# Will this change to a Trainium2 kernel pass its check?

The kernel runs 3 model parts in a row (electra, cnx2, lstm) on the 8 cores of one Trainium2 chip. It is written with Tile and Bass and kept as a source tree under src/, which a build step joins into one file. The check builds it, runs it in the instruction-level simulator with the race detector on, and compares the outputs with a reference. The source before the change passes.

## The change

~~~diff
--- a/src/lstm/chunks.py
+++ b/src/lstm/chunks.py
@@ -6,9 +6,13 @@
         self.piece = self.rows // 8
         self.start = first * BATCH
     def parts(self, kit):
-        return kit.tile(f"part_in{self.q % 2}")[0 : self.rows, :]
+        return kit.tile(f"part_in{LANDING[self.q]}")[0 : self.rows, :]
+    @property
+    def narrow(self):
+        return self.rows == BATCH
     def tile(self, kit, name):
         return kit.tile(f"{name}{self.q}")
-CHUNKS = [Chunk(q, first, steps) for q, (first, steps) in enumerate(((0, 4), (4, 4), (8, 3), (11, 1)))]
+CHUNKS = [Chunk(q, first, steps) for q, (first, steps) in enumerate(((0, 4), (4, 4), (8, 2), (10, 1), (11, 1)))]
+LANDING = (0, 1, 0, 2, 1)
 PIECES = sorted({c.piece for c in CHUNKS})
 
--- a/src/lstm/config.py
+++ b/src/lstm/config.py
@@ -8,6 +8,7 @@
 TRAIL = 544
 FILL = 3
 KH = HID // 128
+THIRDS = 3
 EPS = 1e-5
 def state_column(k):
     return 32 + 64 * k if k < 8 else 64 + 128 * (k - 8)
--- a/src/lstm/load.py
+++ b/src/lstm/load.py
@@ -1,6 +1,6 @@
 from src.common.columns import Columns
 from src.common.kit import P, rows
-from src.lstm.config import CELLS, DIM, GROUP, GROUPS, K
+from src.lstm.config import CELLS, DIM, GROUP, GROUPS, K, THIRDS
 def vectors(kit):
     cols = Columns(kit, "l")
     cols.add("b_mup", kit.ins["lstm_b_mup"])
@@ -27,13 +27,17 @@
     return gate_matrix(kit, "w_back", gates, by_state)
 def projection(kit):
     return [("sp", kit.l_w_o, by_state(kit.l_w_o[:], kit.ins["lstm_w_o"]))]
-def up(kit):
+def feed_forward(kit):
     one = kit.ins["lstm_w_mup"].rearrange("(r c) n -> c r n", c=CELLS)
     two = one[P:CELLS, :, :].rearrange("p (j h) n -> h p j n", h=2)
-    return [("sp", kit.w_mup, [(kit.w_mup[:, 0:8, :], one[0:P]), (kit.w_mup[0:GROUP, 8:K, :], two[0]), (kit.w_mup[GROUP:P, 8:K, :], two[1])])]
-def down(kit, k):
-    return [("sp", kit.w_mdown, [(kit.w_mdown[:, k, :], kit.ins["lstm_w_mdown"][k * P : (k + 1) * P, :])])]
+    up = [(kit.w_mup[:, 4 * i : 4 * i + 4, :], one[0:P, 4 * i : 4 * i + 4, :]) for i in range(2)]
+    up += [(kit.w_mup[i * GROUP : (i + 1) * GROUP, 8:K, :], two[i]) for i in range(2)]
+    down = [(kit.w_mdown[:, k, :], kit.ins["lstm_w_mdown"][k * P : (k + 1) * P, :]) for k in range(3)]
+    return [("sp", kit.w_mup, [part]) for part in up] + [("sp", kit.w_mdown, [part]) for part in down]
 def residual(kit, c):
     src, dst = kit.y1_d[c.start : c.start + c.rows, :].rearrange("p (r c) -> p r c", c=CELLS)[:, rows(kit.pid % 4, 1), :], c.tile(kit, "x_cols")
-    return [("sp", dst, [(dst[:], src)])]
+    if not c.narrow:
+        return [("sp", dst, [(dst[0 : c.rows, :], src)])]
+    n = CELLS // THIRDS
+    return [("sp", dst, [(dst[j * c.rows : (j + 1) * c.rows, 0:n], src[:, :, j * n : (j + 1) * n]) for j in range(THIRDS)])]
 
--- a/src/lstm/mlp.py
+++ b/src/lstm/mlp.py
@@ -1,5 +1,5 @@
 from src.common.kit import ACT, F32, P
-from src.lstm.config import BATCH, DIM, K, KH
+from src.lstm.config import BATCH, DIM, K, KH, THIRDS
 WIDTH = 512
 def up(kit, psum, c):
     nc, h, hid = kit.nc, c.tile(kit, "hT_in"), c.tile(kit, "m_hid")
@@ -10,7 +10,7 @@
             nc.tensor.matmul(out, lhsT=kit.w_mup[:, k, m * P : (m + 1) * P], rhs=h[:, :, k, :], start=k == 0, stop=k == K - 1)
         nc.scalar.activation(hid[:, m, :], ps[:, 0 : c.rows], ACT.Relu, bias=kit.l_col("b_mup", m), scale=1.0)
 def down(kit, psum, ex, c):
-    (narrow if c.rows == BATCH else wide)(kit, psum, ex, c)
+    (narrow if c.narrow else wide)(kit, psum, ex, c)
 def wide(kit, psum, ex, c):
     nc, hid, part = kit.nc, c.tile(kit, "m_hid"), c.tile(kit, "part_out")
     for n in range(DIM // WIDTH):
@@ -22,13 +22,14 @@
     ex.scatter((c.parts(kit), part[0 : c.rows, :], "R (S i) c -> S (R i) c", dict(i=c.piece)))
 def narrow(kit, psum, ex, c):
     nc, hid, part = kit.nc, c.tile(kit, "m_hid"), c.tile(kit, "part_out")
-    thirds, half = DIM // WIDTH, WIDTH // 2
-    ps = psum.tile([P, 512], F32, name="mdown_ps", tag="one")
-    for k in range(KH):
-        for n in range(thirds):
-            nc.tensor.matmul(ps[n * BATCH : (n + 1) * BATCH, :], lhsT=hid[:, k, :], rhs=kit.w_mdown[:, k, n * WIDTH : (n + 1) * WIDTH], start=k == 0, stop=k == KH - 1)
-    rows = slice(0, thirds * BATCH)
-    nc.scalar.copy(part[rows, 0:half], ps[rows, 0:half])
-    nc.vector.tensor_copy(part[rows, half:WIDTH], ps[rows, half:])
-    ex.scatter((c.parts(kit), part[rows, 0:WIDTH], "R (n S i) c -> S (R i) (n c)", dict(n=thirds, i=c.piece)))
+    rows, half = slice(0, THIRDS * BATCH), WIDTH // 2
+    for i in range(2):
+        ps = psum.tile([P, 512], F32, name="mdown_ps", tag="one")
+        for k in range(KH):
+            for n in range(THIRDS):
+                lo = n * WIDTH + i * half
+                nc.tensor.matmul(ps[n * BATCH : (n + 1) * BATCH, 0:half], lhsT=hid[:, k, :], rhs=kit.w_mdown[:, k, lo : lo + half], start=k == 0, stop=k == KH - 1)
+        copy = nc.scalar.copy if i else nc.vector.tensor_copy
+        copy(part[rows, i * half : (i + 1) * half], ps[rows, 0:half])
+    ex.scatter((c.parts(kit), part[rows, 0:WIDTH], "R (n S i) c -> S (R i) (n c)", dict(n=THIRDS, i=c.piece)))
 
--- a/src/lstm/norm.py
+++ b/src/lstm/norm.py
@@ -1,8 +1,8 @@
 from src.common.kit import ALU, BF, F32, P
 from src.lstm.config import CELLS, EPS, GROUP
-def run(kit, work, psum, ex, c):
+def run(kit, work, psum, c):
     nc, v, vectors, n = kit.nc, c.tile(kit, "o_in"), kit.tile(f"vectors{c.piece}"), c.rows
-    tile = lambda name, m, dtype=F32: work.tile([P, m], dtype, name=name)[0:n, :]
+    tile = lambda name, m: work.tile([P, m], F32, name=name)[0:n, :]
     six, mv, both, var = tile("n_stats", 6), tile("n_mv", 2), tile("n_both", 2), tile("n_var", 1)
     nc.vector.bn_stats(six, v[:])
     nc.vector.bn_aggr(mv, six)
@@ -13,13 +13,12 @@
     nc.vector.scalar_tensor_tensor(var, both[:, 0:1], both[:, 0:1], both[:, 1:2], ALU.mult, ALU.subtract)
     nc.vector.tensor_scalar(var, var, -1.0, EPS, ALU.mult, ALU.add)
     nc.gpsimd.tensor_tensor(var, var, kit.minus_half[0:n, :], ALU.pow)
-    mid, h = tile("n_mid", CELLS), tile("n_h", CELLS, BF)
+    mid, h = tile("n_mid", CELLS), c.tile(kit, "normed")[:]
     nc.vector.scalar_tensor_tensor(mid, v[:], both[:, 0:1], vectors[:, 0, :], ALU.subtract, ALU.mult)
     nc.vector.scalar_tensor_tensor(h, mid, var, vectors[:, 1, :], ALU.mult, ALU.add)
-    turned(kit, psum, ex, c, h)
     nc.vector.tensor_tensor(c.tile(kit, "base")[:], v[:], vectors[:, 2, :], ALU.add)
-def turned(kit, psum, ex, c, h):
-    nc, n, out = kit.nc, c.rows, c.tile(kit, "hT_out")
+def turned(kit, psum, ex, c):
+    nc, n, h, out = kit.nc, c.rows, c.tile(kit, "normed"), c.tile(kit, "hT_out")
     ident = kit.ident[0:n, 0:n]
     ps = psum.tile([P, 1024], BF, name="turn_ps", tag="one")
     nc.tensor.transpose(ps[:, 0:n], h[:, 0:P], ident)
--- a/src/lstm/pipeline.py
+++ b/src/lstm/pipeline.py
@@ -3,13 +3,14 @@
 from src.lstm.chunks import CHUNKS
 from src.lstm.config import FILL, STEPS
 GAPS = {
-    0: [("fill", 1, 0), ("load", 0)], 1: [("fill", 1, 1), ("load", 1)], 2: [("fill", 2, 0), ("load", 2)], 3: [("fill", 2, 1), ("old", 1, 0)],
-    4: [("project", 0), ("old", 1, 1)], 5: [("fill", 3, 0), ("norm", 0), ("old", 0, 0)], 6: [("fill", 3, 1), ("old", 0, 1)], 7: [("up", 0)], 8: [("project", 1)],
-    9: [("down", 0), ("norm", 1)], 10: [("total", 0), ("up", 1)], 11: [("store", 0), ("project", 2), ("down", 1)],
+    0: [("fill", 1, 0), ("load", 0)], 1: [("fill", 1, 1), ("load", 1)], 2: [("fill", 2, 0), ("load", 2)], 3: [("fill", 2, 1), ("load", 3)],
+    4: [("project", 0), ("load", 4)], 5: [("fill", 3, 0), ("norm", 0), ("load", 5)], 6: [("turn", 0), ("fill", 3, 1), ("load", 6)],
+    7: [("up", 0), ("old", 1, 0)], 8: [("project", 1), ("old", 1, 1)], 9: [("down", 0), ("norm", 1), ("old", 0, 0)],
+    10: [("turn", 1), ("project", 2), ("total", 0), ("old", 0, 1)], 11: [("up", 1), ("project", 3), ("norm", 2)],
 }
 TAIL = [
-    ("project", 3), ("norm", 2), ("total", 1), ("norm", 3), ("up", 2), ("down", 2), ("up", 3), ("down", 3),
-    ("store", 1), ("total", 2), ("total", 3), ("store", 2), ("store", 3),
+    ("turn", 2), ("down", 1), ("norm", 3), ("project", 4), ("store", 0), ("turn", 3), ("up", 2), ("total", 1), ("norm", 4), ("down", 2), ("up", 3),
+    ("down", 3), ("store", 1), ("turn", 4), ("total", 2), ("total", 3), ("store", 2), ("up", 4), ("down", 4), ("total", 4), ("store", 3), ("store", 4),
 ]
 class Pipeline:
     def __init__(self, kit, work, psum, ex, stream):
@@ -24,13 +25,15 @@
         rows = out.shape[0] // 2
         self.stream.hold(self.kit.trail[0:1, self.done - 1, 32:48])
         self.kit.store(out[half * rows : (half + 1) * rows, :], src[half * rows : (half + 1) * rows, :])
-    def load(self, k):
+    def load(self, i):
         self.stream.hold(self.kit.trail[0:1, self.done - 1, 32:48])
-        self.stream.run(load.down(self.kit, k))
+        self.stream.run([load.feed_forward(self.kit)[i]])
     def project(self, q):
         project.run(self.kit, self.psum, self.ex, CHUNKS[q])
     def norm(self, q):
-        norm.run(self.kit, self.work, self.psum, self.ex, CHUNKS[q])
+        norm.run(self.kit, self.work, self.psum, CHUNKS[q])
+    def turn(self, q):
+        norm.turned(self.kit, self.psum, self.ex, CHUNKS[q])
     def up(self, q):
         mlp.up(self.kit, self.psum, CHUNKS[q])
     def down(self, q):
--- a/src/lstm/plan.py
+++ b/src/lstm/plan.py
@@ -1,6 +1,6 @@
 from src.common.arena import Buffer
 from src.common.kit import BF, F32, P
-from src.lstm.chunks import CHUNKS, PIECES
+from src.lstm.chunks import CHUNKS, LANDING, PIECES
 from src.lstm.config import BATCH, CELLS, DIM, GATES, HID, K, KH, STEPS, TRAIL, WIDE
 def buffers():
     out = [
@@ -27,12 +27,13 @@
             Buffer(f"spread{n}", [8 * n, 15 * n], BF, "conv1", "tail"),
             Buffer(f"mean{n}", [8 * n, 8 * n], F32, "conv1", "tail"),
         ]
-    out += [Buffer(f"part_in{i}", [P, DIM], BF, "start", "tail") for i in range(2)]
+    out += [Buffer(f"part_in{i}", [P, DIM], BF, "start", "tail") for i in set(LANDING)]
     for c in CHUNKS:
         q = c.q
         out += [
-            Buffer(f"x_cols{q}", [c.rows, CELLS], BF, "drive", "tail"),
-            Buffer(f"o_out{q}", [c.rows, CELLS], F32, "steps", "tail"),
+            Buffer(f"x_cols{q}", [P, CELLS], BF, "drive", "tail"),
+            Buffer(f"o_out{q}", [P, CELLS], F32, "steps", "tail"),
+            Buffer(f"normed{q}", [c.rows, CELLS], BF, "steps", "tail"),
             Buffer(f"o_in{q}", [c.rows, CELLS], F32, "start", "tail"),
             Buffer(f"base{q}", [c.rows, CELLS], F32, "steps", "tail"),
             Buffer(f"y2_{q}", [c.rows, CELLS], BF, "steps", "tail"),
--- a/src/lstm/project.py
+++ b/src/lstm/project.py
@@ -1,15 +1,32 @@
 from src.common.kit import ALU, F32, P
-from src.lstm.config import BATCH, CELLS, K, state_column
+from src.lstm.config import BATCH, CELLS, K, THIRDS, state_column
 def run(kit, psum, ex, c):
-    nc, out = kit.nc, c.tile(kit, "o_out")
+    (narrow if c.narrow else wide)(kit, psum, ex, c)
+def state(kit, step, k):
+    col = state_column(k)
+    return kit.trail[:, step, col : col + BATCH]
+def wide(kit, psum, ex, c):
+    out = c.tile(kit, "o_out")[0 : c.rows, :]
     ps = psum.tile([P, 512], F32, name="proj_ps", tag="one")
     rows = [ps[st * BATCH : (st + 1) * BATCH, 0:CELLS] for st in range(c.steps)]
     for st in range(c.steps):
-        nc.tensor.matmul(rows[st], lhsT=kit.ones_row[:, 0:BATCH], rhs=kit.l_b_o[:], start=True, stop=False)
+        kit.nc.tensor.matmul(rows[st], lhsT=kit.ones_row[:, 0:BATCH], rhs=kit.l_b_o[:], start=True, stop=False)
     for k in range(K):
         for st in range(c.steps):
-            col = state_column(k)
-            nc.tensor.matmul(rows[st], lhsT=kit.trail[:, c.first + st, col : col + BATCH], rhs=kit.l_w_o[:, k, :], start=False, stop=k == K - 1)
-    nc.vector.tensor_tensor(out[:], ps[0 : c.rows, 0:CELLS], c.tile(kit, "x_cols")[:], ALU.add)
-    ex.scatter((c.tile(kit, "o_in")[:], out[:], "R (S i) c -> S (R i) c", dict(i=c.piece)))
+            kit.nc.tensor.matmul(rows[st], lhsT=state(kit, c.first + st, k), rhs=kit.l_w_o[:, k, :], start=False, stop=k == K - 1)
+    kit.nc.vector.tensor_tensor(out, ps[0 : c.rows, 0:CELLS], c.tile(kit, "x_cols")[0 : c.rows, :], ALU.add)
+    ex.scatter((c.tile(kit, "o_in")[:], out, "R (S i) c -> S (R i) c", dict(i=c.piece)))
+def narrow(kit, psum, ex, c):
+    n = CELLS // THIRDS
+    part, cols = slice(0, THIRDS * BATCH), [slice(j * n, (j + 1) * n) for j in range(THIRDS)]
+    out, x = c.tile(kit, "o_out")[part, 0:n], c.tile(kit, "x_cols")[part, 0:n]
+    ps = psum.tile([P, 512], F32, name="proj_ps", tag="one")
+    rows = [ps[j * BATCH : (j + 1) * BATCH, 0:n] for j in range(THIRDS)]
+    for j in range(THIRDS):
+        kit.nc.tensor.matmul(rows[j], lhsT=kit.ones_row[:, 0:BATCH], rhs=kit.l_b_o[:, cols[j]], start=True, stop=False)
+    for k in range(K):
+        for j in range(THIRDS):
+            kit.nc.tensor.matmul(rows[j], lhsT=state(kit, c.first, k), rhs=kit.l_w_o[:, k, cols[j]], start=False, stop=k == K - 1)
+    kit.nc.vector.tensor_tensor(out, ps[part, 0:n], x, ALU.add)
+    ex.scatter((c.tile(kit, "o_in")[:], out, "R (n S i) c -> S (R i) (n c)", dict(n=THIRDS, i=c.piece)))
 
--- a/src/schedule.py
+++ b/src/schedule.py
@@ -12,19 +12,19 @@
 from src.lstm import load as lstm_load, plan as lstm_plan, start, tables
 from src.electra.config import HEAD, OWN
 from src.lstm import gates
-from src.lstm.chunks import CHUNKS, PIECES
+from src.lstm.chunks import CHUNKS, LANDING, PIECES
 from src.lstm.config import DIM, KIN, TRAIL
 from src.lstm.pipeline import Pipeline
 ENGINES = {getattr(mybir.EngineType, x) for x in ("PE", "Activation", "DVE", "Pool", "SP")}
 def run(tc, ins, outs):
     kit = Kit(tc, ins, outs)
-    ex = Exchange(kit, 44)
+    ex = Exchange(kit, 48)
     with tc.tile_pool(name="arena", bufs=1) as pool, tc.tile_pool(name="work", bufs=2) as work, tc.tile_pool(name="banks", bufs=1, space=bass.MemoryType.PSUM) as banks:
         kit.sb = Arena(pool, consts.buffers() + electra_plan.buffers() + cnx2_plan.buffers() + lstm_plan.buffers())
         psum = Banks(banks)
         zone.lay_out(kit, heads=HEAD, own=OWN, blocks=KD * MAIN, width=KD * WINDOW, trail=TRAIL)
         ex.landing("zone", "size_in0", "size_in1", "y1T_in")
-        ex.landing("part_in0", "part_in1", *[f"{name}{c.q}" for c in CHUNKS for name in ("o_in", "hT_in")])
+        ex.landing(*[f"part_in{i}" for i in set(LANDING)], *[f"{name}{c.q}" for c in CHUNKS for name in ("o_in", "hT_in")])
         ex.landing_in_dram("y0_d", [640, 512], BF)
         ex.landing_in_dram("y1_d", [384, 768], BF)
         for c in CHUNKS[:-1]:
@@ -50,7 +50,7 @@
     psum.use(one=[0, 1, 2, 3, 4, 5, 6])
     mix.send(kit, ex)
     stream.hold(kit.mix_in[0:1, 0, 0:16])
-    stream.run(electra_load.last(kit) + cnx2_load.first(kit) + own + lstm_load.back(kit, 2, 3) + lstm_load.drive(kit, 0))
+    stream.run(electra_load.last(kit) + cnx2_load.first(kit) + own + lstm_load.back(kit, 2, 3))
     for c in columns[1:]:
         c.turn(psum)
     taps.build(kit, 0, range(3))
@@ -82,7 +82,7 @@
         warm.spin(kit, psum, 6)
         up.run(kit, work, psum, b)
         stream.hold(kit.tile(f"hid{b}")[0:1, 0, 0:16])
-        stream.run(lstm_load.projection(kit) + lstm_load.up(kit) if b else lstm_load.drive(kit, 1, 2))
+        stream.run(lstm_load.drive(kit, 3) + lstm_load.projection(kit) if b else lstm_load.drive(kit, 0, 1))
         down.partial(kit, work, psum, ex, b)
         if b == 0:
             taps.build(kit, 1, range(3, 5))
@@ -100,7 +100,7 @@
                 cnx2_out.turned(kit, ex, half)
         if b == 0:
             stream.hold(kit.u1[0:1, 5, 0:16])
-            stream.run(lstm_load.drive(kit, 3) + cnx2_load.rest(kit))
+            stream.run(cnx2_load.rest(kit) + lstm_load.drive(kit, 2))
     cnx2_out.rows(kit, psum, ex)
 def third_layer(kit, ex, work, psum, stream):
     psum.use(gates_a=[0, 1], gates_b=[2, 3], one=[4, 5, 6])
~~~

## Review

The change splits the third LSTM chunk in two, moves loads and adds turn steps. How does src/schedule.py order the stages, the stream calls and the landings?

~~~text
$ cat -n src/schedule.py | sed -n '1,80p'
1	from concourse import bass, mybir
2	from src.common import consts, warm, zone
3	from src.common.arena import Arena
4	from src.common.exchange import Exchange
5	from src.common.kit import BF, Kit
6	from src.common.psum import Banks
7	from src.common.stream import Stream
8	from src.electra import attention, ffn, load as electra_load, mix, out as electra_out, plan as electra_plan, qkv
9	from src.cnx2 import down, enter, load as cnx2_load, out as cnx2_out, plan as cnx2_plan, taps, up
10	from src.cnx2.config import BLOCKS, HALO, HALVES, KD, MAIN, WINDOW
11	from src.cnx2.conv import Conv, send
12	from src.lstm import load as lstm_load, plan as lstm_plan, start, tables
13	from src.electra.config import HEAD, OWN
14	from src.lstm import gates
15	from src.lstm.chunks import CHUNKS, PIECES
16	from src.lstm.config import DIM, KIN, TRAIL
17	from src.lstm.pipeline import Pipeline
18	ENGINES = {getattr(mybir.EngineType, x) for x in ("PE", "Activation", "DVE", "Pool", "SP")}
19	def run(tc, ins, outs):
20	    kit = Kit(tc, ins, outs)
21	    ex = Exchange(kit, 44)
22	    with tc.tile_pool(name="arena", bufs=1) as pool, tc.tile_pool(name="work", bufs=2) as work, tc.tile_pool(name="banks", bufs=1, space=bass.MemoryType.PSUM) as banks:
23	        kit.sb = Arena(pool, consts.buffers() + electra_plan.buffers() + cnx2_plan.buffers() + lstm_plan.buffers())
24	        psum = Banks(banks)
25	        zone.lay_out(kit, heads=HEAD, own=OWN, blocks=KD * MAIN, width=KD * WINDOW, trail=TRAIL)
26	        ex.landing("zone", "size_in0", "size_in1", "y1T_in")
27	        ex.landing("part_in0", "part_in1", *[f"{name}{c.q}" for c in CHUNKS for name in ("o_in", "hT_in")])
28	        ex.landing_in_dram("y0_d", [640, 512], BF)
29	        ex.landing_in_dram("y1_d", [384, 768], BF)
30	        for c in CHUNKS[:-1]:
31	            ex.landing_in_dram(f"y2_d{c.q}", [c.rows, DIM], BF)
32	        with ex.open(), tc.manual_schedule(engines=ENGINES):
33	            stream = Stream(kit)
34	            first_layer(kit, ex, work, psum, stream)
35	            second_layer(kit, ex, work, psum, stream)
36	            third_layer(kit, ex, work, psum, stream)
37	def first_layer(kit, ex, work, psum, stream):
38	    stream.run(electra_load.first(kit))
39	    consts.build(kit)
40	    psum.use(one=[0, 1, 2, 3, 4, 5, 6])
41	    warm.spin(kit, psum, 8)
42	    columns = [electra_load.vectors(kit), cnx2_load.vectors(kit), lstm_load.vectors(kit)]
43	    stream.run(columns[0].loads("act"))
44	    everyones, own = lstm_load.small(kit)
45	    stream.run(columns[1].loads("pool") + columns[2].loads("pool"))
46	    stream.run(electra_load.own_rows(kit) + electra_load.rest(kit) + cnx2_load.gains(kit) + everyones + lstm_load.back(kit, 0, 1))
47	    qkv.run(kit, psum)
48	    psum.use(two=[0, 2], mix=[4], low=[6], high=[7])
49	    attention.run(kit, work, psum)
50	    psum.use(one=[0, 1, 2, 3, 4, 5, 6])
51	    mix.send(kit, ex)
52	    stream.hold(kit.mix_in[0:1, 0, 0:16])
53	    stream.run(electra_load.last(kit) + cnx2_load.first(kit) + own + lstm_load.back(kit, 2, 3) + lstm_load.drive(kit, 0))
54	    for c in columns[1:]:
55	        c.turn(psum)
56	    taps.build(kit, 0, range(3))
57	    warm.spin(kit, psum, 6)
58	    mix.run(kit, work, psum)
59	    ffn.up(kit, psum)
60	    taps.build(kit, 0, range(3, 6))
61	    ffn.down(kit, work, psum)
62	    electra_out.send(kit, ex)
63	def second_layer(kit, ex, work, psum, stream):
64	    nc = kit.nc
65	    psum.use(one=[0, 1, 2], sum=[3, 6], two=[4], small=[6])
66	    enter.run(kit, psum)
67	    conv = Conv(kit, psum, 0)
68	    for half in HALVES:
69	        conv.run(half)
70	    for b in range(BLOCKS):
71	        send(kit, work, psum, ex, b, conv)
72	        if b == 0:
73	            enter.residual(kit, 0, kit.taken0, 0, WINDOW, masked=True)
74	            taps.build(kit, 1, range(2))
75	            taps.build(kit, 1, range(2, 3), nc.scalar)
76	        else:
77	            down.keep_full(kit, 0, totals)
78	            enter.residual(kit, 1, [kit.x1_full[:, a, :] for a in range(KD)], HALO, MAIN)
79	            for n in PIECES:
80	                tables.build(kit, work, psum, n)
~~~

Where does src/lstm/plan.py place the buffers that load, norm and project touch, and over which phases?

~~~text
$ cat -n src/lstm/plan.py | sed -n '1,44p'
1	from src.common.arena import Buffer
2	from src.common.kit import BF, F32, P
3	from src.lstm.chunks import CHUNKS, PIECES
4	from src.lstm.config import BATCH, CELLS, DIM, GATES, HID, K, KH, STEPS, TRAIL, WIDE
5	def buffers():
6	    out = [
7	        Buffer("l_rows", [P, P], BF, "start", "mix"),
8	        Buffer("l_cols", [P, P], F32, "start", "tail"),
9	        Buffer("w_back", [P, K, GATES], BF, "start", "steps"),
10	        Buffer("w_in", [P, K, GATES], BF, "start", "steps"),
11	        Buffer("b_in", [1, GATES], BF, "start", "steps"),
12	        Buffer("h0", [BATCH, DIM], BF, "start", "drive"),
13	        Buffer("c0", [BATCH, CELLS], BF, "start", "drive"),
14	        Buffer("h0T", [P, K, BATCH], BF, "start", "steps"),
15	        Buffer("cell", [P, WIDE], F32, "start", "steps"),
16	        Buffer("zone", [P, STEPS * TRAIL], BF, "start", "tail"),
17	        Buffer("l_w_o", [P, K, CELLS], BF, "enter", "tail"),
18	        Buffer("l_b_o", [1, CELLS], BF, "start", "tail"),
19	        Buffer("w_mup", [P, K, HID], BF, "enter", "tail"),
20	        Buffer("w_mdown", [P, KH, DIM], BF, "enter", "tail"),
21	        Buffer("norm8", [8, 3, CELLS], BF, "start", "conv1"),
22	    ]
23	    for n in PIECES:
24	        out += [
25	            Buffer(f"pick{n}", [8, 8 * n], BF, "conv1", "conv1"),
26	            Buffer(f"vectors{n}", [8 * n, 3, CELLS], BF, "conv1", "tail"),
27	            Buffer(f"spread{n}", [8 * n, 15 * n], BF, "conv1", "tail"),
28	            Buffer(f"mean{n}", [8 * n, 8 * n], F32, "conv1", "tail"),
29	        ]
30	    out += [Buffer(f"part_in{i}", [P, DIM], BF, "start", "tail") for i in range(2)]
31	    for c in CHUNKS:
32	        q = c.q
33	        out += [
34	            Buffer(f"x_cols{q}", [c.rows, CELLS], BF, "drive", "tail"),
35	            Buffer(f"o_out{q}", [c.rows, CELLS], F32, "steps", "tail"),
36	            Buffer(f"o_in{q}", [c.rows, CELLS], F32, "start", "tail"),
37	            Buffer(f"base{q}", [c.rows, CELLS], F32, "steps", "tail"),
38	            Buffer(f"y2_{q}", [c.rows, CELLS], BF, "steps", "tail"),
39	            Buffer(f"hT_out{q}", [P, K, c.piece], BF, "steps", "tail"),
40	            Buffer(f"hT_in{q}", [P, 8, K, c.piece], BF, "start", "tail"),
41	            Buffer(f"m_hid{q}", [P, KH, c.rows], BF, "steps", "tail"),
42	            Buffer(f"part_out{q}", [P, DIM], BF, "steps", "tail"),
43	        ]
44	    return out
~~~

How does src/common/arena.py turn the phase names of a buffer into byte offsets and which overlaps does it allow?

~~~text
$ cat -n src/common/arena.py | sed -n '1,45p'
1	from concourse import mybir
2	STAGES = (
3	    "start", "qkv", "attend", "mix", "ffn", "enter", "conv0", "up0", "down0", "conv1", "up1", "down1", "leave", "drive", "steps", "tail",
4	)
5	ALIGN = 32
6	CAPACITY = 176 * 1024
7	class Buffer:
8	    def __init__(self, name, shape, dtype, born, dies):
9	        self.name, self.shape, self.dtype = name, list(shape), dtype
10	        self.born, self.dies = STAGES.index(born), STAGES.index(dies)
11	        size = mybir.dt.size(dtype)
12	        for d in shape[1:]:
13	            size *= d
14	        self.size, self.offset = -(-size // ALIGN) * ALIGN, None
15	def place(buffers):
16	    placed = []
17	    for b in buffers:
18	        at = 0
19	        for other in sorted(placed, key=lambda o: o.offset):
20	            together = other.born <= b.dies and b.born <= other.dies
21	            if together and at < other.offset + other.size and other.offset < at + b.size:
22	                at = other.offset + other.size
23	        b.offset = at
24	        placed.append(b)
25	    return max(b.offset + b.size for b in buffers)
26	def assign(buffers):
27	    life = lambda b: b.dies - b.born
28	    orders = (lambda b: -b.size, lambda b: -life(b) * b.size, lambda b: (-life(b), -b.size), lambda b: (b.born, -b.size), lambda b: (-b.dies, -b.size))
29	    keys = [lambda b, key=key: (life(b) < len(STAGES) - 1, key(b)) for key in orders]
30	    best = min(keys, key=lambda key: place(sorted(buffers, key=key)))
31	    top = place(sorted(buffers, key=best))
32	    need = max(sum(b.size for b in buffers if b.born <= s <= b.dies) for s in range(len(STAGES)))
33	    assert top <= CAPACITY, f"the arena needs {top} bytes a partition, {need} at the fullest stage"
34	    return top
35	class Arena:
36	    def __init__(self, pool, plans):
37	        self.pool, self.tiles = pool, {}
38	        self.plan = {b.name: b for b in plans}
39	        assert len(self.plan) == len(plans), "a name is planned twice"
40	        self.top = assign(plans)
41	    def __getitem__(self, name):
42	        if name not in self.tiles:
43	            b = self.plan[name]
44	            self.tiles[name] = self.pool.tile(b.shape, b.dtype, name=name, offset=b.offset)
45	        return self.tiles[name]
~~~

Lines 21 to 31 of src/schedule.py create Exchange with 44 and register the landings. What does the number passed to Exchange in src/common/exchange.py limit, and how are arrivals counted and waited for?

~~~text
$ cat -n src/common/exchange.py | sed -n '1,25p'
1	from contextlib import contextmanager
2	from src.common.kit import CORES
3	GROUP = [list(range(CORES))]
4	class Exchange:
5	    def __init__(self, kit, sems):
6	        self.kit, self.count, self.landings, self.cc = kit, sems, [], None
7	    def landing(self, *names):
8	        self.landings += [self.kit.sb[name] for name in names]
9	    def landing_in_dram(self, name, shape, dtype):
10	        self.kit.t[name] = self.kit.nc.dram_tensor(name, shape, dtype)[:, :]
11	        self.landings.append(self.kit.t[name])
12	    @contextmanager
13	    def open(self):
14	        with self.kit.tc.collective(replica_groups=GROUP, shared_outs=[x[:] for x in self.landings], sems=self.count) as cc:
15	            self.cc, self.free = cc, list(cc.sems)
16	            yield
17	    def _send(self, parts, form):
18	        sem, total = self.free.pop(0), 0
19	        for out, src, pattern, *sizes in parts:
20	            total += self.cc.remote_dma_broadcast_einops(out, src, remote_sem=sem, sizes=sizes[0] if sizes else None, **{form: pattern})
21	        self.cc.wait_inc(sem, total, acquire=[part[0] for part in parts])
22	    def gather(self, *parts):
23	        self._send(parts, "repeat")
24	    def scatter(self, *parts):
25	        self._send(parts, "rearrange")
~~~

How does src/lstm/pipeline.py interleave the gaps with the steps?

~~~text
$ cat -n src/lstm/pipeline.py | sed -n '1,53p'
1	from src.common import warm
2	from src.lstm import gates, leave, load, mlp, norm, project, step
3	from src.lstm.chunks import CHUNKS
4	from src.lstm.config import FILL, STEPS
5	GAPS = {
6	    0: [("fill", 1, 0), ("load", 0)], 1: [("fill", 1, 1), ("load", 1)], 2: [("fill", 2, 0), ("load", 2)], 3: [("fill", 2, 1), ("old", 1, 0)],
7	    4: [("project", 0), ("old", 1, 1)], 5: [("fill", 3, 0), ("norm", 0), ("old", 0, 0)], 6: [("fill", 3, 1), ("old", 0, 1)], 7: [("up", 0)], 8: [("project", 1)],
8	    9: [("down", 0), ("norm", 1)], 10: [("total", 0), ("up", 1)], 11: [("store", 0), ("project", 2), ("down", 1)],
9	}
10	TAIL = [
11	    ("project", 3), ("norm", 2), ("total", 1), ("norm", 3), ("up", 2), ("down", 2), ("up", 3), ("down", 3),
12	    ("store", 1), ("total", 2), ("total", 3), ("store", 2), ("store", 3),
13	]
14	class Pipeline:
15	    def __init__(self, kit, work, psum, ex, stream):
16	        self.kit, self.work, self.psum, self.ex, self.stream = kit, work, psum, ex, stream
17	        self.gates, self.done = {}, 0
18	    def fill(self, q, g):
19	        if q not in self.gates:
20	            self.gates[q] = gates.open_fill(self.psum)
21	        gates.fill(self.kit, self.gates[q], q, g)
22	    def old(self, i, half):
23	        out, src = self.kit.outs[i], (self.kit.y0_d, self.kit.y1_d)[i]
24	        rows = out.shape[0] // 2
25	        self.stream.hold(self.kit.trail[0:1, self.done - 1, 32:48])
26	        self.kit.store(out[half * rows : (half + 1) * rows, :], src[half * rows : (half + 1) * rows, :])
27	    def load(self, k):
28	        self.stream.hold(self.kit.trail[0:1, self.done - 1, 32:48])
29	        self.stream.run(load.down(self.kit, k))
30	    def project(self, q):
31	        project.run(self.kit, self.psum, self.ex, CHUNKS[q])
32	    def norm(self, q):
33	        norm.run(self.kit, self.work, self.psum, self.ex, CHUNKS[q])
34	    def up(self, q):
35	        mlp.up(self.kit, self.psum, CHUNKS[q])
36	    def down(self, q):
37	        mlp.down(self.kit, self.psum, self.ex, CHUNKS[q])
38	    def total(self, q):
39	        leave.total(self.kit, self.psum, self.ex, CHUNKS[q])
40	    def store(self, q):
41	        leave.store(self.kit, CHUNKS[q])
42	    def run(self):
43	        warm.spin(self.kit, self.psum, 10)
44	        for g in range(2):
45	            self.fill(0, g)
46	        for i in range(STEPS):
47	            step.run(self.kit, self.work, self.ex, self.gates[i // FILL], i)
48	            self.done = i + 1
49	            self.emit(GAPS[i])
50	        self.emit(TAIL)
51	    def emit(self, items):
52	        for name, *args in items:
53	            getattr(self, name)(*args)
~~~

The pipeline lines showed that emit runs GAPS after each step and TAIL last. Open hazards: part_in reuse under LANDING, the Exchange count of 48, arena capacity. Which engines read part_in in src/lstm/leave.py, and how many sends does it make?

~~~text
$ cat -n src/lstm/leave.py | sed -n '1,15p'
1	from src.common.kit import ALU, F32, P
2	from src.lstm import tables
3	from src.lstm.chunks import CHUNKS
4	from src.lstm.config import CELLS, DIM
5	def landing(kit, c):
6	    return kit.y1T_in[0 : c.rows].rearrange("p r a t -> p (r a t)")[:, 0:DIM] if c is CHUNKS[-1] else c.tile(kit, "y2_d")
7	def total(kit, psum, ex, c):
8	    nc, parts, y2 = kit.nc, c.parts(kit), c.tile(kit, "y2_")
9	    ps = psum.tile([P, 512], F32, name="y2_ps", tag="one")
10	    for r in range(8):
11	        nc.tensor.matmul(ps[0 : c.rows, 0:CELLS], lhsT=tables.columns_of(kit, c.piece, r), rhs=parts[:, r * CELLS : (r + 1) * CELLS], start=r == 0, stop=r == 7)
12	    nc.vector.tensor_tensor(y2[:], ps[0 : c.rows, 0:CELLS], c.tile(kit, "base")[:], ALU.add)
13	    ex.gather((landing(kit, c), y2[:], "R (g i) c -> S (R i) (g c)", dict(i=c.piece)))
14	def store(kit, c):
15	    kit.store(kit.outs[2][c.start : c.start + c.rows, :], landing(kit, c))
~~~

Lines 17 to 21 of src/common/exchange.py pop one semaphore for each gather or scatter, with 44 before and 48 after the change. Where in the whole of src/ is each gather, scatter, wait or Exchange send made?

~~~text
$ grep -rnE 'ex\.(gather|scatter)|remote_dma|wait_inc|part_in|cc\.|alloc_semaphore|def parts|\.parts\(' src
src/electra/mix.py:5:    ex.scatter((kit.mix_in[:], kit.mix_out[:], "R e S t -> S e R t"))
src/electra/out.py:4:    ex.gather((kit.y0_d[FIRST:, :], y0[HALO : HALO + MAIN, :], "R p d -> S (R p) d"), (kit.y0_d[0:FIRST, :], y0[WINDOW:OWN, :], "R p d -> S (R p) d"))
src/cnx2/down.py:35:        ex.scatter((landing(kit, b)[:, :, half, :], out[:, :, half, :], "R p S a t -> S p R a t"))
src/cnx2/grn.py:16:    ex.gather((kit.tile(f"size_in{b}")[:], mine[:], "R p c -> S p R c"))
src/cnx2/conv.py:23:        ex.gather((kit.h_in[:, :, half, :], out[:, half, :], "R p a t -> S p R a t"))
src/cnx2/out.py:4:    ex.gather((kit.y1T_in[:, :, half, :], kit.u2[:, half, :], "R p a t -> S p R a t"))
src/cnx2/out.py:11:    ex.gather((kit.y1_d, kit.y1[:], "R p d -> S (R p) d"))
src/schedule.py:27:        ex.landing("part_in0", "part_in1", *[f"{name}{c.q}" for c in CHUNKS for name in ("o_in", "hT_in")])
src/common/stream.py:5:        self.ring = [kit.tc.alloc_semaphore(f"stream{i}") for i in range(RING)]
src/common/exchange.py:15:            self.cc, self.free = cc, list(cc.sems)
src/common/exchange.py:20:            total += self.cc.remote_dma_broadcast_einops(out, src, remote_sem=sem, sizes=sizes[0] if sizes else None, **{form: pattern})
src/common/exchange.py:21:        self.cc.wait_inc(sem, total, acquire=[part[0] for part in parts])
src/lstm/step.py:22:    ex.gather(
src/lstm/norm.py:32:    ex.gather((c.tile(kit, "hT_in")[:], out[:], "R p k i -> S p R k i"))
src/lstm/mlp.py:22:    ex.scatter((c.parts(kit), part[0 : c.rows, :], "R (S i) c -> S (R i) c", dict(i=c.piece)))
src/lstm/mlp.py:33:    ex.scatter((c.parts(kit), part[rows, 0:WIDTH], "R (n S i) c -> S (R i) (n c)", dict(n=thirds, i=c.piece)))
src/lstm/project.py:14:    ex.scatter((c.tile(kit, "o_in")[:], out[:], "R (S i) c -> S (R i) c", dict(i=c.piece)))
src/lstm/plan.py:30:    out += [Buffer(f"part_in{i}", [P, DIM], BF, "start", "tail") for i in range(2)]
src/lstm/leave.py:8:    nc, parts, y2 = kit.nc, c.parts(kit), c.tile(kit, "y2_")
src/lstm/leave.py:13:    ex.gather((landing(kit, c), y2[:], "R (g i) c -> S (R i) (g c)", dict(i=c.piece)))
src/lstm/chunks.py:8:    def parts(self, kit):
src/lstm/chunks.py:9:        return kit.tile(f"part_in{self.q % 2}")[0 : self.rows, :]
~~~

Leave, norm, mlp and project show four sends for each chunk, matching 44 plus 4; leave.total reads part_in by matmul at line 11. What constants (BATCH, CELLS, DIM, FILL, STEPS, TRAIL) in src/lstm/config.py set the counts and sizes?

~~~text
$ cat -n src/lstm/config.py | sed -n '1,15p'
1	STEPS, BATCH, DIM, HID = 12, 32, 1536, 384
2	CELLS, GROUPS, GROUP = 192, 3, 64
3	ORDER = (0, 2, 1)
4	GATES = 4 * CELLS
5	K = DIM // 128
6	KIN = 6
7	WIDE = GROUPS * BATCH
8	TRAIL = 544
9	FILL = 3
10	KH = HID // 128
11	EPS = 1e-5
12	def state_column(k):
13	    return 32 + 64 * k if k < 8 else 64 + 128 * (k - 8)
14	def gate_columns(w, g, i):
15	    return w.rearrange("n (g m t) -> n g t m", g=2, t=GROUPS)[:, g, ORDER[i], :]
~~~

The plan at line 17 to 20 of src/lstm/plan.py gives l_w_o, w_mup and w_mdown the stages enter to tail, while CAPACITY is 176 KB. Which large buffers of src/cnx2/plan.py live in the late stages beside the LSTM buffers?

~~~text
$ cat -n src/cnx2/plan.py | sed -n '1,35p'
1	from src.common.arena import Buffer
2	from src.common.kit import BF, F32, P
3	from src.cnx2.config import BLOCKS, DIM, HID, KD, KH, MAIN, ROWS, TAPS, WIDTHS, WINDOW
4	def buffers():
5	    out = [
6	        Buffer("c_rows", [P, P], BF, "start", "mix"),
7	        Buffer("c_cols", [P, P], F32, "start", "leave"),
8	        Buffer("edge", [P, WINDOW], F32, "start", "conv0"),
9	        Buffer("u0", [P, 4, WINDOW], BF, "enter", "conv0"),
10	        Buffer("x1_full", [P, KD, WINDOW], F32, "down0", "conv1"),
11	        Buffer("y1", [MAIN, DIM], BF, "leave", "tail"),
12	        Buffer("y1T_in", [P, 8, KD, MAIN], BF, "start", "tail"),
13	        Buffer("plain", [P, KD, ROWS], F32, "up0", "down1"),
14	    ]
15	    for b in range(BLOCKS):
16	        w = WIDTHS[b]
17	        last = "leave" if b else "down1"
18	        out += [
19	            Buffer(f"c_g_a{b}", [MAIN, DIM], BF, "start", f"conv{b}"),
20	            Buffer(f"c_b_a{b}", [MAIN, DIM], BF, "start", f"conv{b}"),
21	            Buffer(f"c_w_up{b}", [P, KD, HID], BF, "enter" if b else "start", f"up{b}"),
22	            Buffer(f"c_w_down{b}", [P, KH, DIM], BF, "enter" if b else "start", f"down{b}"),
23	            Buffer(f"diag{b}", [P, KD, TAPS, P], BF, "conv0" if b else "start", f"conv{b}"),
24	            Buffer(f"bl{b}", [P, KD], F32, "enter", f"down{b}"),
25	            Buffer(f"xb{b}", [P, KD, w], F32, "enter" if b == 0 else "conv1", f"down{b}"),
26	            Buffer(f"h_out{b}", [P, KD, MAIN], BF, f"conv{b}", f"up{b}"),
27	            Buffer(f"hid{b}", [P, KH, ROWS], BF, f"up{b}", f"down{b}"),
28	            Buffer(f"scaled{b}", [P, KH, ROWS], BF, f"up{b}", f"down{b}"),
29	            Buffer(f"squares{b}", [P, KH], F32, f"up{b}", f"up{b}"),
30	            Buffer(f"size_out{b}", [1, 1], F32, f"up{b}", f"down{b}"),
31	            Buffer(f"size_in{b}", [1, 8, 1], F32, "start", "tail"),
32	            Buffer(f"y_out{b}", [P, 8, KD, w], BF, f"down{b}", last),
33	            Buffer(f"u{b + 1}", [P, KD, w], BF, f"down{b}", last),
34	        ]
35	    return out
~~~

The arena peak must be summed. Which buffers do the electra files plan beside the early-stage landings?

~~~text
$ grep -rnE 'Buffer\(|^[A-Z, ]+ = |for .*range|for .* in ' src/electra/plan.py
5:    return [Buffer(f"x_sb{i}", [P, DIM], BF, "start", "qkv") for i in range(TILES)] + [
6:        Buffer("w_qk", [P, KD, 2 * HEAD], BF, "start", "qkv"),
7:        Buffer("w_v", [P, KD, HEAD], BF, "start", "qkv"),
8:        Buffer("b_v", [1, HEAD], BF, "start", "qkv"),
9:        Buffer("e_rows", [P, P], BF, "start", "qkv"),
10:        Buffer("e_cols", [P, P], F32, "start", "ffn"),
11:        Buffer("x_own", [OWN, DIM], BF, "start", "mix"),
12:        Buffer("e_w_o", [HEAD, 8, DIM], BF, "start", "mix"),
13:        Buffer("e_b_o", [1, DIM], BF, "start", "mix"),
14:        Buffer("e_b_down", [1, DIM], BF, "start", "ffn"),
15:        Buffer("e_g_a", [SPREAD, DIM], BF, "start", "mix"),
16:        Buffer("e_b_a", [SPREAD, DIM], BF, "start", "mix"),
17:        Buffer("e_g_m", [SPREAD, DIM], BF, "start", "ffn"),
18:        Buffer("e_b_m", [SPREAD, DIM], BF, "start", "ffn"),
19:        Buffer("e_w_up", [P, KD, HID], BF, "start", "ffn"),
20:        Buffer("e_w_down", [P, KH, DIM], BF, "start", "ffn"),
21:        Buffer("xT", [P, KD, ROWS], BF, "qkv", "qkv"),
22:        Buffer("b_q_scaled", [P, 1], F32, "qkv", "qkv"),
23:        Buffer("qT", [HEAD, ROWS], BF, "qkv", "attend"),
24:        Buffer("kT", [HEAD, ROWS], BF, "qkv", "attend"),
25:        Buffer("v", [P, TILES, HEAD], BF, "qkv", "attend"),
26:        Buffer("pT", [P, TILES, ROWS], BF, "attend", "attend"),
27:        Buffer("mix_out", [HEAD, 8, OWN], BF, "attend", "mix"),
28:        Buffer("x1", [OWN, DIM], BF, "mix", "ffn"),
29:        Buffer("x1T", [P, KD, OWN], BF, "ffn", "ffn"),
30:        Buffer("e_hid", [P, KH, OWN], BF, "ffn", "ffn"),
31:        Buffer("y0", [OWN, DIM], BF, "ffn", "tail"),
~~~

The arena sum needs numbers for the names in src/cnx2/plan.py and src/electra/plan.py. What values and which constant buffers do the modules of src/ assign?

~~~text
$ grep -rnE '^[A-Z][A-Z0-9_, ]+ = [^{]|Buffer\("(ident|ones|minus|held|warm)' src
src/electra/config.py:1:ROWS, DIM, HID, HEAD = 640, 512, 2048, 64
src/electra/config.py:2:TILES = ROWS // 128
src/electra/config.py:3:KD = DIM // 128
src/electra/config.py:4:KH = HID // 128
src/electra/config.py:5:FIRST = 256
src/electra/config.py:6:MAIN, HALO, EXTRA = 48, 3, 32
src/electra/config.py:7:WINDOW = MAIN + 2 * HALO
src/electra/config.py:8:OWN = WINDOW + EXTRA
src/electra/config.py:9:SPREAD = 96
src/electra/config.py:10:SCALE = 0.125
src/electra/config.py:11:EPS = 1e-5
src/electra/attention.py:5:SPLIT = 3
src/cnx2/config.py:1:ROWS, DIM, HID = 384, 768, 384
src/cnx2/config.py:2:ALL_HID = 3072
src/cnx2/config.py:3:BLOCKS = 2
src/cnx2/config.py:4:KD, KH = DIM // 128, HID // 128
src/cnx2/config.py:5:MAIN, HALO, TAPS = 48, 3, 7
src/cnx2/config.py:6:WINDOW = MAIN + 2 * HALO
src/cnx2/config.py:7:EPS = 1e-6
src/cnx2/config.py:8:HALVES = (slice(0, 3), slice(3, 6))
src/cnx2/config.py:9:WIDTHS = (WINDOW, MAIN)
src/common/kit.py:2:BF, F32 = mybir.dt.bfloat16, mybir.dt.float32
src/common/kit.py:3:ACT = mybir.ActivationFunctionType
src/common/kit.py:4:ALU = mybir.AluOpType
src/common/kit.py:5:AX = mybir.AxisListType
src/common/kit.py:6:CORES = 8
src/common/kit.py:8:STORE = 1024
src/common/arena.py:2:STAGES = (
src/common/arena.py:5:ALIGN = 32
src/common/arena.py:6:CAPACITY = 176 * 1024
src/common/stream.py:1:RING = 24
src/common/psum.py:2:BANK = 2048
src/common/psum.py:3:IDLE = 7
src/common/consts.py:6:        Buffer("ident", [P, P], BF, "start", "tail"),
src/common/consts.py:7:        Buffer("ones_row", [1, 512], BF, "start", "tail"),
src/common/consts.py:8:        Buffer("ones_f", [P, P], F32, "start", "tail"),
src/common/consts.py:9:        Buffer("minus_half", [P, 1], F32, "start", "tail"),
src/common/consts.py:12:        Buffer("held", [1, 16], BF, "start", "tail"),
src/common/exchange.py:3:GROUP = [list(range(CORES))]
src/common/shards.py:1:CORES = ("core_a", "core_b", "hbm")
(60 lines in all)
~~~

The grep showed qkv-stage buffers of src/electra/plan.py and sizes; five constants are listed, while lines 10 and 11 of src/common/consts.py were not printed. What do these lines add to the arena at the stage qkv?

~~~text
$ cat -n src/common/consts.py | sed -n '1,20p'
1	from concourse.masks import make_identity
2	from src.common.arena import Buffer
3	from src.common.kit import ACT, BF, F32, P
4	def buffers():
5	    return [
6	        Buffer("ident", [P, P], BF, "start", "tail"),
7	        Buffer("ones_row", [1, 512], BF, "start", "tail"),
8	        Buffer("ones_f", [P, P], F32, "start", "tail"),
9	        Buffer("minus_half", [P, 1], F32, "start", "tail"),
10	        Buffer("half", [P, 1], F32, "start", "tail"),
11	        Buffer("spare", [1, 1], F32, "start", "tail"),
12	        Buffer("held", [1, 16], BF, "start", "tail"),
13	        Buffer("zeros", [P, 512], BF, "start", "tail"),
14	    ]
15	def build(kit):
16	    nc = kit.nc
17	    make_identity(nc, kit.ident[:])
18	    for name, value in (("zeros", 0.0), ("ones_row", 1.0), ("ones_f", 1.0), ("minus_half", -0.5), ("half", 0.5)):
19	        nc.vector.memset(kit.tile(name)[:], value)
20	    nc.scalar.activation(kit.spare[:], kit.half[0:1, :], ACT.Exp)
~~~

The consts lines answered the arena question: zeros, half and spare bring the constants to 2944 bytes, and the stage qkv to 179392 of 180224. Does the changed kernel pass the check?

## Verdict

1. The change makes five chunks, splits norm from turn, shares three part_in tiles, moves loads and adds four sends.
2. part_in0: down 2 overwrites what total 0 read (leave.py line 11, matmul). Before, project 2 followed total 0; now it precedes it. On each core turn 2 follows total 0 on the PE under manual_schedule, its gather fills hT_in2, and up 2 then down 2 need every core's piece. part_in1 is guarded likewise: total 1, turn 4, up 4, down 4. Closed.
3. Sends: four more for the one added chunk match 44 to 48, each on its own semaphore. A limit on slots was not read; open, small.
4. Every turn, up, down, total and store in GAPS and TAIL follows its producer, so a cycle is unlikely.
5. Memory weighs most: 171040 bytes at start plus 8352 at qkv make 179392 of 180224. Placing by size, worked by hand, likely ends near 179776, so it fits narrowly.
6. Encoding of the float32 n-grouped scatter was not read; mlp.py line 33 has the same pattern. Open, likely harmless. Outcome: passes.

Forecast: passes.

## The check

~~~text
tile_stack_electra_cnx2_lstm.py: 45 modules, 1219 lines
Relative error of output 0 in the simulator: 3.222e-03
Relative error of output 1 in the simulator: 4.461e-03
Relative error of output 2 in the simulator: 5.401e-03
1 passed
~~~

## What the pass rests on

The check answered that the changed kernel passes, with relative errors of 3.222e-03, 4.461e-03 and 5.401e-03. The choice under test is LANDING, which keeps chunk 3 off part_in1 while total 1 may still read it on another core. Does the detector report a race when chunks 3 and 4 trade buffers?

LANDING sends chunk 3 to part_in2 because its partial sums may leave one core before another has run total 1. In TAIL, turn 3 stands ahead of total 1, so the arrival of hT_in3 proves nothing about total 1; down 3 follows on pieces sent before it. With chunk 3 in part_in1 and chunk 4 in part_in2, the scatters of down 3, each writing four of the rows 0 to 31 of part_in1 on every core, may land while the total 1 matmul of a slower core may still read them. The race detector should find this pair unordered.

~~~diff
--- a/src/lstm/chunks.py
+++ b/src/lstm/chunks.py
@@ -13,6 +13,6 @@
     def tile(self, kit, name):
         return kit.tile(f"{name}{self.q}")
 CHUNKS = [Chunk(q, first, steps) for q, (first, steps) in enumerate(((0, 4), (4, 4), (8, 2), (10, 1), (11, 1)))]
-LANDING = (0, 1, 0, 2, 1)
+LANDING = (0, 1, 0, 1, 2)
 PIECES = sorted({c.piece for c in CHUNKS})
 
~~~

The build should succeed with the same arena size, and the simulator run likely stops with RaceCondition on part_in1, between a remote write from down of chunk 3 and the PE read in total of chunk 1.

~~~text
tile_stack_electra_cnx2_lstm.py: 45 modules, 1219 lines
E   concourse.bass_interp.WorkerRaceCondition: Worker process crashed during simulation: 1 (exit code 1), 2 (exit code 1), 3 (exit code 1), 4 (exit code 1), 5 (exit code 1), 6 (exit code 1), 7 (exit code 1), 8 (exit code 1)
E   Worker 1 raised bass_rust.RaceCondition: Multi-core race on part_in1_108: prior op issued by core 0, current op issued by core 2 (detected on core 0)
E   WRITE(part_in1_108) without proper synchronization with prior op READ(part_in1_108) which is core 0 PE instruction #3866, but this WRITE is only synchronized with core 0 PE instructions through #3792.
E   Prior Instruction I-3342 :  PE Matmult wait:S[Activation_88]>=135 out=[dt.float32@y2_ps_3341_set:[[512, 128], [1, 192]]] in=[dt.bfloat16@part_in1_108_set:[[1536, 128], [1, 192]], dt.bfloat16@spread16_1252_set+112:[[240, 128], [1, 128]]] start_tensor_calc=True stop_tensor_calc=False tile_size=(128, 128) tile_position=(0, 0) ldweights=False  layer=timed_kernel
E   Current Instruction I-3456 :  PL RemoteDMABroadcastHostgenTriggerAnt wait:S[Activation_88]>=143 out=[dt.bfloat16@part_in1_108_set:[[1536, 32], [1, 1536]]] in=[dt.bfloat16@part_out3_3433_set:[[1536, 96], [1, 512]]] contiguous_bytes=1024 remote_sem=142 remote_sem_name=collective_41_88 local_sem_update=SyncUpdate(sync_type='semaphore', id=190, ant_name='DMAHOSTGEN3_88', update_mode='sem-add-imm', update_value=16, update_reg=None) src_stride_d=1048576 src_stride_i=8388608 src_stride_j=262144 dst_stride_s=1048576 dst_stride_i=1024 dst_stride_j=262144 dim_i=3 dim_j=4 dst_shared=False cce=0 cce_dtype=0 replica_group_size=8 port_peer_only=False  layer=timed_kernel
E   Prior READ AP: PhysicalAccessPattern(ap=[[1536, 128], [1, 192]], offset=0, dtype=dt.bfloat16, dynamic_ap_info=None, memref='part_in1_108', memsetref='part_in1_108_set', shape_register=None, bass_ap=None)
E   Current WRITE AP: PhysicalAccessPattern(ap=[[1536, 4], [512, 3], [1, 512]], offset=12288, dtype=dt.bfloat16, dynamic_ap_info=None, memref='part_in1_108', memsetref='part_in1_108_set', shape_register=None, bass_ap=None)
E   Shadow view of prior READ:2264
E   Shadow view of current WRITE:2324
E   Prior Instruction Traceback:
E     File "test_sim_stack_electra_cnx2_lstm.py", line 1161, in test_tile_stack_electra_cnx2_lstm
E       _rtest()
E     File "test_sim_stack_electra_cnx2_lstm.py", line 867, in test_tile_stack_electra_cnx2_lstm
E       _ret = tile_stack_electra_cnx2_lstm_kernel(tc, ins, outs)
E     File "src/main.py:6, in tile_stack_electra_cnx2_lstm_kernel
E       schedule__run(tc, ins, outs)
E     File "src/schedule.py:36, in schedule__run
E       schedule__third_layer(kit, ex, work, psum, stream)
E     File "src/schedule.py:109, in schedule__third_layer
E       lstm_pipeline__Pipeline(kit, work, psum, ex, stream).run()
E     File "src/lstm/pipeline.py:53, in run
E       self.emit(lstm_pipeline__TAIL)
E     File "src/lstm/pipeline.py:56, in emit
E       getattr(self, name)(*args)
E     File "src/lstm/pipeline.py:42, in total
E       lstm_leave__total(self.kit, self.psum, self.ex, lstm_chunks__CHUNKS[q])
E     File "src/lstm/leave.py:11, in lstm_leave__total
E       nc.tensor.matmul(ps[0 : c.rows, 0:lstm_config__CELLS], lhsT=lstm_tables__columns_of(kit, c.piece, r), rhs=parts[:, r * lstm_config__CELLS : (r + 1) * lstm_config__CELLS], start=r == 0, stop=r == 7)
E   Current Instruction Traceback:
E     File "test_sim_stack_electra_cnx2_lstm.py", line 1161, in test_tile_stack_electra_cnx2_lstm
E       _rtest()
E     File "test_sim_stack_electra_cnx2_lstm.py", line 867, in test_tile_stack_electra_cnx2_lstm
E       _ret = tile_stack_electra_cnx2_lstm_kernel(tc, ins, outs)
E     File "src/main.py:6, in tile_stack_electra_cnx2_lstm_kernel
E       schedule__run(tc, ins, outs)
E     File "src/schedule.py:36, in schedule__run
E       schedule__third_layer(kit, ex, work, psum, stream)
E     File "src/schedule.py:109, in schedule__third_layer
E       lstm_pipeline__Pipeline(kit, work, psum, ex, stream).run()
E     File "src/lstm/pipeline.py:53, in run
...
E       trigger = self.tc.nc.gpsimd.remote_dma_broadcast_einops(
E     File "concourse/bass.py", line 830, in remote_dma_broadcast_einops
E   (The other workers' errors are in this exception's `raised`, and on stderr.)
1 failed
~~~

## Why

In src/lstm/chunks.py, LANDING puts chunk 3 in part_in2, and chunk 4 reuses part_in1. In TAIL, total 1 precedes turn 4, whose gather fills hT_in4, which up 4 reads before down 4 scatters. Swapping the landings of chunks 3 and 4 alone brought RaceCondition: core 2's write to part_in1 from part_out3 was synchronized with core 0's PE only through #3792, while the total matmul reading part_in1 was #3866. That run bears out keeping chunk 3 off part_in1; it does not isolate the turn 4 path, nor the reuse of part_in0 by chunk 2.

In the versions that passed, the total reading a reused part_in tile came before the overwriting chunk's hT_in gather in emission order; in the one that failed, turn 3 came before total 1.

Read before the verdict: src/schedule.py:1-80, src/lstm/plan.py:1-44, src/common/arena.py:1-45, src/common/exchange.py:1-25, src/lstm/pipeline.py:1-53, src/lstm/leave.py:1-15, src/lstm/config.py:1-15, src/cnx2/plan.py:1-35, src/common/consts.py:1-20.
